# Will this change to a Trainium2 kernel pass its check?

The kernel runs 3 model parts in a row (mamba780, stable3, mt5d) on the 8 cores of one Trainium2 chip. It is written with Tile and Bass and kept as a source tree under src/, which a build step joins into one file. The check builds it, runs it in the instruction-level simulator with the race detector on, and compares the outputs with a reference. The source before the change passes.

## The change

~~~diff
--- a/src/mt5d/source.py
+++ b/src/mt5d/source.py
@@ -1,16 +1,11 @@
 from src.common.arena import BF16
 from src.mt5d import config as c
 class Source:
-    def __init__(self, g, p, tickets):
-        self.g, self.p, self.tickets, self.count, self.free, self.open = g, p, tickets, 0, {}, g.open
+    def __init__(self, g, p):
+        self.g, self.p, self.count, self.free = g, p, 0, {}
     def turn(self, engines):
         g, p = self.g, self.p
         nc, pe, act, dve = g.nc, g.pe, g.act, g.dve
-        if self.open is not g.open:
-            self.open, self.free, self.tickets = g.open, {}, ()
-        for ticket in self.tickets:
-            nc.tensor.wait_ge(*ticket)
-        self.tickets = ()
         for letter in engines:
             kt, side = self.count, self.count % 2
             ps = g.arena.bank(6 + side, BF16)[:, :c.MEM]
@@ -24,26 +19,26 @@
             self.free[side] = count.sem, count.up(copy(p.mt[:, kt, :], ps))
             self.count += 1
         g.finished(p.mem, p.mt, g.consts.ident, g.arena.pairs[3])
-def project(g, p, ready=()):
-    nc, pe, act, dve = g.nc, g.pe, g.act, g.dve
-    for ticket in ready:
-        nc.tensor.wait_ge(*ticket)
-    for half in range(2):
-        ps = g.arena.bank(6 + half)[:, :c.MEM // 2]
+    def keys(self, g, half):
+        p, nc, pe, act = self.p, g.nc, g.pe, g.act
+        ps = g.arena.bank(half)[:, :c.MEM // 2]
         cols = slice(c.MEM // 2 * half, c.MEM // 2 * (half + 1))
         for kt in range(c.KT):
             last = nc.tensor.matmul(ps, p.wck[:, kt, :], p.mt[:, kt, cols], start=kt == 0, stop=kt == c.KT - 1)
         done = pe.up(last)
         nc.scalar.wait_ge(pe.sem, done)
-        keys = act.up(nc.scalar.copy(p.ckt[:, cols], ps))
-    ps = g.arena.bank(7)[:, :c.MT * c.OWN].rearrange("p (m c) -> p m c", m=c.MT)
-    nc.tensor.wait_ge(act.sem, keys)
-    for m in range(c.MT):
-        for kt in range(c.KT):
-            last = nc.tensor.matmul(ps[:, m, :], p.mt[:, kt, 128 * m:128 * m + 128], p.wcv[:, kt, :], start=kt == 0, stop=kt == c.KT - 1)
-    done = pe.up(last)
-    nc.vector.wait_ge(pe.sem, done)
-    for i, cols in enumerate((slice(0, 64), slice(64, 96))):
-        dve.up(nc.vector.tensor_copy(p.cv[:, :, i, cols], ps[:, :, cols]))
-    g.finished(p.mt, p.wck, p.ckt, p.wcv, p.cv, g.arena.pairs[3])
+        act.up(nc.scalar.copy(p.ckt[:, cols], ps))
+        g.finished(p.mt, p.wck, p.ckt, g.arena.pairs[0])
+    def values(self):
+        g, p = self.g, self.p
+        nc, pe, act = g.nc, g.pe, g.act
+        ps = g.arena.bank(7)[:, :c.MT * c.OWN].rearrange("p (m c) -> p m c", m=c.MT)
+        for m in range(c.MT):
+            for kt in range(c.KT):
+                last = nc.tensor.matmul(ps[:, m, :], p.mt[:, kt, 128 * m:128 * m + 128], p.wcv[:, kt, :], start=kt == 0, stop=kt == c.KT - 1)
+        done = pe.up(last)
+        nc.scalar.wait_ge(pe.sem, done)
+        for i, cols in enumerate((slice(0, 64), slice(64, 96))):
+            act.up(nc.scalar.copy(p.cv[:, :, i, cols], ps[:, :, cols]))
+        g.finished(p.mt, p.wcv, p.cv, g.arena.pairs[3])
 
--- a/src/schedule.py
+++ b/src/schedule.py
@@ -55,7 +55,7 @@
     with g.section("mamba out"):
         finish.finish(g, m)
     x.gather(m.y0[:], m.y[:], "R p c -> S p R c")
-    nc.scalar.dma_start(out=by_core(outs[0][:, :]), in_=m.y0[:])
+    nc.gpsimd.dma_start(out=by_core(outs[0][:, :]), in_=m.y0[:])
     with g.section("turn b"):
         turns.turn("ADADADADAD")
 def stable(g, m, s, t, at, x, ins, outs, turns):
@@ -70,6 +70,7 @@
         turns.turn("DADAD")
         project.project(g, s, at, range(2, 5))
         v_loads = s_load.cache(g, s.v[:5], ins["stable3_v_past"])
+        nc.sync.wait_ge(g.pe.sem, at.h_read)
         s_load.out_weights(g, s, ins, at, at.pid)
         nc.sync.wait_ge(*own)
         nc.sync.wait_ge(g.dve.sem, at.h)
@@ -82,13 +83,19 @@
         for n in range(sc.THIRDS):
             scores.scores(g, s, at, turns, n)
             softmax.softmax(g, s, at, n)
-        values.new_weights(g, s, at)
         for n in range(sc.THIRDS):
             values.values(g, s, at, v_loads, n)
+        values.new_weights(g, s, at)
         values.finish(g, s, at)
+        nc.sync.wait_ge(g.pe.sem, at.scored)
+        t_load.rows(g, ins, "mem", t.mem)
+        t_load.heads(g, ins, at.pid, ("w_ck", "w_cv"), (t.wck, t.wcv))
     x.gather(s.every[:, :32 * sc.B].rearrange("p (r h b) -> p r h b", r=8, h=sc.HEADS), s.mix[:], "R p h b -> S p R h b")
+    src = source.Source(g, t)
+    with g.section("source"):
+        prepare.prepare(g, t)
+        src.turn("ADADAD")
     with g.section("head out"):
-        prepare.prepare(g, t)
         out.out(g, s, s.y_head, s.x_head, s.wo_head, 2, sc.HEAD_OUT)
         nc.sync.wait_ge(g.pe.sem, g.pe.n)
         t_load.heads(g, ins, at.pid, ("w_q", "w_k", "w_v"), (t.wq, t.wk, t.wv))
@@ -96,27 +103,23 @@
     with g.section("rest out"):
         out.out(g, s, s.y_rest, s.x_rest, s.wo_rest, 4, sc.REST_OUT)
     x.gather(t.rests[:], s.y_rest[:], "R p c -> S p R c")
-    nc.scalar.dma_start(out=by_core(outs[1][:, :768]), in_=t.x[:])
-    nc.scalar.dma_start(out=by_core(outs[1][:, 768:1536]), in_=t.rests[:, :, :sc.MID_OUT])
-    nc.scalar.dma_start(out=by_core(outs[1][:, 1536:]), in_=t.rests[:, :, sc.MID_OUT:])
-def decoder(g, t, at, x, ins, outs):
+    return src
+def decoder(g, t, at, x, ins, outs, src):
     nc = g.nc
     every1, every2 = (e[:].rearrange("p (r t) -> p r t", r=8) for e in (t.every1, t.every2))
     with g.section("own attention"):
         t_norm.norm(g, t, at, t.x, 0)
         nc.sync.wait_ge(g.pe.sem, g.pe.n)
-        mem = t_load.rows(g, ins, "mem", t.mem)
         own_attention.projections(g, t, at)
-        src = source.Source(g, t, mem)
+        src.keys(g, 0)
         own_attention.scores(g, t, at)
+        src.keys(g, 1)
         own_attention.mix(g, t, at)
-        t_load.heads(g, ins, at.pid, ("w_ck", "w_cv"), (t.wck, t.wcv))
         t_load.out_weights(g, ins, "w_o", t.wo)
         t_load.heads(g, ins, at.pid, ("w_cq",), (t.wcq,))
     x.gather(every1, t.mix[:], "R p t -> S p R t")
-    with g.section("source"):
-        src.turn("ADADAD")
-        source.project(g, t, src.free.values())
+    with g.section("source values"):
+        src.values()
     with g.section("cross attention"):
         halves = add_out.add_out(g, t, at, t.every1, t.wo, t.x, t.x1)
         t_norm.norm(g, t, at, t.x1, 1, halves)
@@ -143,6 +146,9 @@
         forward.activate(g, t, at)
         forward.parts(g, t, at)
     x.deal(t.every3[:], t.parts[:], "R p S c -> S p R c")
+    nc.sync.dma_start(out=by_core(outs[1][:, :768]), in_=t.x[:])
+    nc.sync.dma_start(out=by_core(outs[1][:, 768:1536]), in_=t.rests[:, :, :sc.MID_OUT])
+    nc.sync.dma_start(out=by_core(outs[1][:, 1536:]), in_=t.rests[:, :, sc.MID_OUT:])
     with g.section("last"):
         forward.finish(g, t)
     x.gather(t.last[:], t.y[:], "R p c -> S p R c")
@@ -150,10 +156,9 @@
 def run(g, m, s, t, x, ins, outs):
     at = SimpleNamespace(pb={})
     m.g_o = g.vectors.add(ins["mamba780_g_o"])
-    s.gain, s.bias = (g.vectors.add(ins["stable3_" + name]) for name in ("g_a", "b_a"))
     t.gains = [g.vectors.add(ins["mt5d_" + name]) for name in ("g_a", "g_c", "g_m")]
     turns = keys.Keys(g, s)
     mamba(g, m, s, at, x, ins, outs, turns)
-    stable(g, m, s, t, at, x, ins, outs, turns)
-    decoder(g, t, at, x, ins, outs)
+    src = stable(g, m, s, t, at, x, ins, outs, turns)
+    decoder(g, t, at, x, ins, outs, src)
 
--- a/src/stable3/load.py
+++ b/src/stable3/load.py
@@ -3,16 +3,16 @@
 def vectors(p, ins):
     def get(name):
         return ins["stable3_" + name]
-    loads = []
+    loads = [(p.gb, p.gb[:, i, :], get(name).rearrange("(p k) -> p k", k=c.KT)) for i, name in enumerate(("g_a", "b_a"))]
     for i, name in enumerate(("cos", "sin")):
         for s in range(2):
             loads.append((p.turn, p.turn[:, i, c.ROT * s:c.ROT * (s + 1)], get(name)[0:1, :].to_broadcast([c.B, c.ROT])))
     return loads
 def projections(g, p, ins):
     for i, tile in enumerate(p.w):
-        rows = slice(128 * c.GROUP * i, 128 * c.GROUP * (i + 1))
         for j, name in enumerate(("w_q", "w_k", "w_v")):
-            g.stream.load(tile, tile[:, :, c.OWN * j:c.OWN * (j + 1)], ins["stable3_" + name][rows, :].rearrange("(k p) c -> p k c", p=128))
+            rows = ins["stable3_" + name].rearrange("(p k) c -> p k c", k=c.KT)[:, c.GROUP * i:c.GROUP * (i + 1), :]
+            g.stream.load(tile, tile[:, :, c.OWN * j:c.OWN * (j + 1)], rows)
 def cache(g, tiles, source, start=0):
     tickets = []
     for first in range(c.IN_TILE * start, c.IN_TILE * len(tiles), c.IN_LOAD):
--- a/src/stable3/norm.py
+++ b/src/stable3/norm.py
@@ -6,6 +6,7 @@
     nc, k, act, dve, pool = g.nc, g.consts, g.act, g.dve, g.pool
     x = y0[:].rearrange("p r c -> p (r c)")
     at.sin = pool.up(nc.gpsimd.tensor_scalar(p.turn[:, 1, :c.ROT], p.turn[:, 1, :c.ROT], -1.0, None, Alu.mult))
+    at.gain = pool.up(nc.gpsimd.tensor_copy(p.gain[:], p.gb[:]))
     sums = dve.up(nc.vector.tensor_reduce(p.sums[:], x.rearrange("p (i c) -> p i c", i=3), Axis.X, Alu.add))
     nc.vector.wait_ge(dve.sem, sums)
     mean = dve.up(nc.vector.scalar_tensor_tensor(p.sums[:], p.sums[:], 1.0, p.weights[:], Alu.mult, Alu.mult, accum_out=p.mean[:]))
@@ -18,26 +19,27 @@
     log = act.up(nc.scalar.activation(p.log[:], p.var[:], Act.Ln, scale=1.0 / c.D, bias=k.eps6[:]))
     nc.scalar.wait_ge(act.sem, log)
     at.rstd = act.up(nc.scalar.activation(p.rstd[:], p.log[:], Act.Exp, scale=-0.5))
-    g.finished(y0, p.sums, p.weights, p.mean, p.h, p.sq, p.var, p.log, p.rstd, p.turn, k.eps6)
+    g.finished(y0, p.sums, p.weights, p.mean, p.h, p.sq, p.var, p.log, p.rstd, p.turn, p.gain, p.gb, k.eps6)
 def norm(g, p, at, y0):
-    nc, k, pe, act, dve = g.nc, g.consts, g.pe, g.act, g.dve
+    nc, k, pe, act, dve, pool = g.nc, g.consts, g.pe, g.act, g.dve, g.pool
     x = y0[:].rearrange("p r c -> p (r c)")
     nc.vector.wait_ge(act.sem, at.rstd)
-    for third, bank in enumerate((0, 1, 5)):
-        cols = slice(512 * third, 512 * third + 512)
-        h = at.h = dve.up(nc.vector.tensor_scalar(p.h[:, cols], x[:, cols], p.mean[:], p.rstd[:], Alu.add, Alu.mult))
-        nc.tensor.wait_ge(dve.sem, h)
+    for out, cols in ((slice(0, c.INNER), slice(0, c.INNER)), (slice(c.INNER, c.D), slice(0, c.REPEAT))):
+        at.h = dve.up(nc.vector.tensor_scalar(p.h[:, out], x[:, cols], p.mean[:], p.rstd[:], Alu.add, Alu.mult))
+    nc.tensor.wait_ge(dve.sem, at.h)
+    nc.vector.wait_ge(pool.sem, at.gain)
+    nc.scalar.wait_ge(pool.sem, at.gain)
+    for bank, tiles in ((0, range(0, 7)), (1, range(7, 13)), (5, range(13, c.KT))):
         ps = g.arena.bank(bank, BF16)
-        for i in range(4):
-            turned = nc.tensor.transpose(ps[:, 128 * i:128 * i + 128], p.h[:, 512 * third + 128 * i:512 * third + 128 * i + 128], k.ident[:])
-        done = pe.up(turned)
-        engine = nc.scalar if bank == 1 else nc.vector
-        engine.wait_ge(pe.sem, done)
-        for kt in [*range(4 * third, 4 * third + 4), *range(4 * third + 12, min(4 * third + 16, c.KT))]:
-            src, gain, bias = ps[:, 128 * (kt % 12 % 4) + 32:128 * (kt % 12 % 4) + 128], p.gain[:, kt:kt + 1], p.bias[:, kt:kt + 1]
+        for i, kt in enumerate(tiles):
+            turned = nc.tensor.transpose(ps[:, 128 * i:128 * i + 128], p.h[:, kt::c.KT], k.ident[:])
+        at.h_read = pe.up(turned)
+        (nc.scalar if bank == 1 else nc.vector).wait_ge(pe.sem, at.h_read)
+        for i, kt in enumerate(tiles):
+            src, gain, bias = ps[:, 128 * i + 32:128 * i + 128], p.gain[:, 0, kt:kt + 1], p.gain[:, 1, kt:kt + 1]
             if bank == 1:
                 at.ht_act = act.up(nc.scalar.activation(p.ht[:, kt, :], src, Act.Identity, scale=gain, bias=bias))
             else:
                 at.ht_dve = dve.up(nc.vector.tensor_scalar(p.ht[:, kt, :], src, gain, bias, Alu.mult, Alu.add))
-    g.finished(y0, p.mean, p.h, p.rstd, g.vectors.columns, p.ht, k.ident, g.arena.pairs[0], g.arena.pairs[2])
+    g.finished(y0, p.mean, p.h, p.rstd, p.gain, p.ht, k.ident, g.arena.pairs[0], g.arena.pairs[2])
 
--- a/src/stable3/plan.py
+++ b/src/stable3/plan.py
@@ -11,10 +11,10 @@
         self.w = [third.take(f"s_w{i}", [128, c.GROUP, 3 * c.OWN], BF16) for i in range(c.KT // c.GROUP)]
         take(first, "wo_head", [c.HEAD, 32, c.HEAD_OUT], BF16)
         take(first, "wo_rest", [c.HEAD, 32, c.REST_OUT], BF16)
-        take(second, "h", [128, c.INNER], BF16)
+        take(r.first.again(), "h", [128, c.D], BF16)
         take(second, "every", [c.HEAD, 32 * c.B + 32], BF16)
         for name, shape, dtype in (
-            ("turn", [c.B, 2, 2 * c.ROT], BF16),
+            ("gb", [128, 2, c.KT], BF16), ("gain", [128, 2, c.KT], F32), ("turn", [c.B, 2, 2 * c.ROT], BF16),
             ("sums", [128, 3], F32), ("weights", [128, 3], F32), ("mean", [128, 1], F32), ("sq", [128, 2], F32), ("var", [128, 1], F32),
             ("log", [128, 1], F32), ("rstd", [128, 1], F32),
             ("ht", [128, c.KT, c.B], BF16), ("qk", [c.B, 2, c.HEADS, c.HEAD], F32), ("swap", [c.B, 2, c.HEADS, 2, c.ROT], F32),
--- a/src/stable3/scores.py
+++ b/src/stable3/scores.py
@@ -12,8 +12,8 @@
             last = nc.tensor.matmul(bank[:, col:col + 4 * count], flat[:, chunk:chunk + 128], p.qb[:, done:done + count, pair, :],
                                     start=(pair % 16, j) == (0, 0), stop=(pair % 16, j) == (15, 4), skip_group_check=True)
             done += count
-    scored = pe.up(last)
-    nc.vector.wait_ge(pe.sem, scored)
+    at.scored = pe.up(last)
+    nc.vector.wait_ge(pe.sem, at.scored)
     for h in range(c.HEADS):
         quad = slice(32 * h, 32 * h + 32)
         at.st = dve.up(nc.vector.transpose(p.st[quad, n, :], bank[quad, :].rearrange("p (b s h) -> p h s b", s=4, h=4)[:, h]))
~~~

## Review

The diff moves loads, transposes and projections inside src/schedule.py and adds two sync waits there, while it drops several waits in src/mt5d/source.py. What does the order of sections, loads and waits look like in src/schedule.py up to the decoder before the change?

~~~text
$ cat -n src/schedule.py | sed -n '28,107p'
28	        at.late = g.stream.vectors("m_late", nc.sync, m_load.late(m, ins, at.pid))
29	        m_load.weights(g, m, ins, at, at.pid)
30	        at.rows = g.stream.vectors("rows", nc.sync, g.vectors.loads)
31	        g.stream.vectors("s_vectors", nc.sync, s_load.vectors(s, ins))
32	        s_load.cache(g, s.k, ins["stable3_k_past"])
33	        s_load.projections(g, s, ins)
34	        switch(g, LOG_EXP)
35	        at.ready = consts.build(g)
36	        at.cleared = links.clear(g, m)
37	        masks.masks(g, s, at)
38	        m_norm.norm(g, m, at)
39	        decay.steps(g, m, at)
40	        switch(g, EXP_TANH)
41	        conv.diagonals(g, m, at)
42	        at.pair = conv.conv(g, m, at, m.w_pair, at.w_pair, (3, 2), (4, 5))
43	        decay.fade(g, m, at)
44	        links.links(g, m, at)
45	        at.val = conv.conv(g, m, at, m.w_val, at.w_val, (0, 3), (6, 7))
46	        links.weighted(g, m, at)
47	        at.vectors = g.vectors.turn(g, at.rows, 2)
48	        gate.gate(g, m, at)
49	        mix.mix(g, m, at)
50	        mix.parts(g, m, at)
51	        switch(g, LOG_EXP)
52	    x.deal(m.every[:].bitcast(INT32), m.mine[:].bitcast(INT32), "R p S c -> S p R c")
53	    with g.section("turn a"):
54	        turns.turn("ADADADADAD")
55	    with g.section("mamba out"):
56	        finish.finish(g, m)
57	    x.gather(m.y0[:], m.y[:], "R p c -> S p R c")
58	    nc.scalar.dma_start(out=by_core(outs[0][:, :]), in_=m.y0[:])
59	    with g.section("turn b"):
60	        turns.turn("ADADADADAD")
61	def stable(g, m, s, t, at, x, ins, outs, turns):
62	    nc = g.nc
63	    with g.section("attention"):
64	        own = s_load.residual(g, s, m.y0, nc.gpsimd.partition_id())
65	        s_norm.stats(g, s, at, m.y0)
66	        turns.turn("DA")
67	        s_norm.norm(g, s, at, m.y0)
68	        turns.turn("ADA")
69	        project.project(g, s, at, range(0, 2))
70	        turns.turn("DADAD")
71	        project.project(g, s, at, range(2, 5))
72	        v_loads = s_load.cache(g, s.v[:5], ins["stable3_v_past"])
73	        s_load.out_weights(g, s, ins, at, at.pid)
74	        nc.sync.wait_ge(*own)
75	        nc.sync.wait_ge(g.dve.sem, at.h)
76	        v_loads += s_load.cache(g, s.v, ins["stable3_v_past"], 5)
77	        values.clear(g, s, at)
78	        project.keep_values(g, s, at)
79	        project.turn(g, s, at)
80	        queries.queries(g, s, at)
81	        softmax.new_scores(g, s, at)
82	        for n in range(sc.THIRDS):
83	            scores.scores(g, s, at, turns, n)
84	            softmax.softmax(g, s, at, n)
85	        values.new_weights(g, s, at)
86	        for n in range(sc.THIRDS):
87	            values.values(g, s, at, v_loads, n)
88	        values.finish(g, s, at)
89	    x.gather(s.every[:, :32 * sc.B].rearrange("p (r h b) -> p r h b", r=8, h=sc.HEADS), s.mix[:], "R p h b -> S p R h b")
90	    with g.section("head out"):
91	        prepare.prepare(g, t)
92	        out.out(g, s, s.y_head, s.x_head, s.wo_head, 2, sc.HEAD_OUT)
93	        nc.sync.wait_ge(g.pe.sem, g.pe.n)
94	        t_load.heads(g, ins, at.pid, ("w_q", "w_k", "w_v"), (t.wq, t.wk, t.wv))
95	    x.gather(t.x[:], s.y_head[:], "R p c -> S p R c")
96	    with g.section("rest out"):
97	        out.out(g, s, s.y_rest, s.x_rest, s.wo_rest, 4, sc.REST_OUT)
98	    x.gather(t.rests[:], s.y_rest[:], "R p c -> S p R c")
99	    nc.scalar.dma_start(out=by_core(outs[1][:, :768]), in_=t.x[:])
100	    nc.scalar.dma_start(out=by_core(outs[1][:, 768:1536]), in_=t.rests[:, :, :sc.MID_OUT])
101	    nc.scalar.dma_start(out=by_core(outs[1][:, 1536:]), in_=t.rests[:, :, sc.MID_OUT:])
102	def decoder(g, t, at, x, ins, outs):
103	    nc = g.nc
104	    every1, every2 = (e[:].rearrange("p (r t) -> p r t", r=8) for e in (t.every1, t.every2))
105	    with g.section("own attention"):
106	        t_norm.norm(g, t, at, t.x, 0)
107	        nc.sync.wait_ge(g.pe.sem, g.pe.n)
~~~

Cache loads for s.k and projections start inside the mamba part, and v loads sit at lines 72 to 76. The diff moves tile h to r.first.again() in src/stable3/plan.py. Which tiles share the regions first, second and third there, and in which order?

~~~text
$ cat -n src/stable3/plan.py | sed -n '1,60p'
1	from src.common.arena import BF16, F32
2	from src.stable3 import config as c
3	class Plan:
4	    def __init__(self, r):
5	        def take(region, name, shape, dtype):
6	            tensor = region.take("s_" + name, shape, dtype)
7	            setattr(self, name, tensor)
8	        keys, values, first, second, third = (x.again() for x in (r.keys, r.values, r.first, r.second, r.third))
9	        self.k = [keys.take(f"s_k{i}", [128, c.IN_TILE, c.ROW], BF16) for i in range(c.B // c.IN_TILE)]
10	        self.v = [values.take(f"s_v{i}", [128, c.IN_TILE, c.ROW], BF16) for i in range(c.B // c.IN_TILE)]
11	        self.w = [third.take(f"s_w{i}", [128, c.GROUP, 3 * c.OWN], BF16) for i in range(c.KT // c.GROUP)]
12	        take(first, "wo_head", [c.HEAD, 32, c.HEAD_OUT], BF16)
13	        take(first, "wo_rest", [c.HEAD, 32, c.REST_OUT], BF16)
14	        take(second, "h", [128, c.INNER], BF16)
15	        take(second, "every", [c.HEAD, 32 * c.B + 32], BF16)
16	        for name, shape, dtype in (
17	            ("turn", [c.B, 2, 2 * c.ROT], BF16),
18	            ("sums", [128, 3], F32), ("weights", [128, 3], F32), ("mean", [128, 1], F32), ("sq", [128, 2], F32), ("var", [128, 1], F32),
19	            ("log", [128, 1], F32), ("rstd", [128, 1], F32),
20	            ("ht", [128, c.KT, c.B], BF16), ("qk", [c.B, 2, c.HEADS, c.HEAD], F32), ("swap", [c.B, 2, c.HEADS, 2, c.ROT], F32),
21	            ("q", [c.B, c.OWN], BF16), ("v_new", [c.B, c.OWN], BF16), ("s_new", [c.B, c.HEADS], F32),
22	            ("qt", [c.HEAD, c.HEADS, c.B], BF16), ("shift", [c.HEAD, 320], BF16),
23	            ("new", [128, c.THIRDS], F32), ("top", [128, c.THIRDS], F32), ("shift_by", [128, c.THIRDS], F32), ("total", [128, c.THIRDS], F32),
24	            ("p_new", [128, c.THIRDS], F32), ("inverse", [128, c.THIRDS], F32),
25	            ("by_seq", [c.B, 32], F32),
26	            ("third", [c.B, c.THIRDS], F32),
27	            ("by_pair", [128, 32], F32),
28	            ("by_head", [128, c.HEADS], F32),
29	            ("x_head", [c.B, c.HEAD_OUT], BF16), ("x_rest", [c.B, c.REST_OUT], BF16),
30	        ):
31	            take(r.rest, name, shape, dtype)
32	        work = r.third.again()
33	        for name, shape, dtype in (
34	            ("product", [c.B, c.HEADS, c.HEAD], F32), ("s_spread", [c.B, c.HEADS, 32], F32), ("qb", [128, 12, c.B // 2, c.HEADS], BF16),
35	            ("st", [128, c.THIRDS, c.PAST], F32), ("e", [128, c.THIRDS, c.PAST], BF16), ("p", [128, c.THIRDS, c.PAST], BF16),
36	            ("pb", [128, c.THIRDS, c.LOW, 32, c.HEADS], BF16), ("p_spread", [128, c.THIRDS, 32], F32),
37	            ("new_diag", [c.B, c.HEADS, c.B], BF16), ("mix", [c.HEAD, c.HEADS, c.B], BF16),
38	            ("y_head", [c.B, c.HEAD_OUT], BF16), ("y_rest", [c.B, c.REST_OUT], BF16),
39	        ):
40	            take(work, name, shape, dtype)
41	        self.spare = work
~~~

The diff also names t.mem, t.wck and t.wcv, which now load inside the attention section, and the tile mt, which src.turn fills. In which regions does src/mt5d/plan.py, the sister of the plan in the diff, place them?

~~~text
$ cat -n src/mt5d/plan.py | sed -n '1,60p'
1	from src.common.arena import BF16, F32
2	from src.mt5d import config as c
3	class Plan:
4	    def __init__(self, r, spare):
5	        def take(region, name, shape, dtype):
6	            setattr(self, name, region.take("t_" + name, shape, dtype))
7	        keys, values = r.keys.again(), r.values.again()
8	        for name, shape in (
9	            ("wq", [128, c.KT, c.QK]), ("wk", [128, c.KT, c.QK]), ("wv", [128, c.KT, c.OWN]), ("wo", [c.OWN, 8, c.D]),
10	            ("mem", [128, c.MT, c.D]), ("wck", [128, c.KT, c.QK]), ("wcv", [128, c.KT, c.OWN]), ("wcq", [128, c.KT, c.QK]),
11	            ("wco", [c.OWN, 8, c.D]), ("wg", [128, c.KT, c.HID]), ("wu", [128, c.KT, c.HID]), ("wd", [128, c.HT, c.D]),
12	            ("x", [c.T, 8, c.OWN]), ("every1", [c.OWN, 8 * c.T]), ("every2", [c.OWN, 8 * c.T]),
13	            ("every3", [c.T, 8, c.OWN]), ("last", [c.T, 8, c.OWN]), ("rests", [c.T, 8, 224]),
14	        ):
15	            take(keys, name, shape, BF16)
16	        for name, shape in (
17	            ("qt", [128, 2, c.T]),
18	            ("v", [c.T, 2, c.OWN]),
19	            ("cv", [128, c.MT, 2, c.OWN]),
20	            ("hide", [c.T, 2, c.T]),
21	        ):
22	            take(spare, name, shape, BF16)
23	        for name, shape, dtype in (
24	            ("junk", [c.T, c.D], BF16), ("ssq", [c.T, 1], F32), ("log", [c.T, 1], F32), ("rstd", [c.T, 1], F32), ("rdiag", [c.T, c.T], F32),
25	            ("rb", [128, c.T], F32), ("xt", [128, c.KT, c.T], BF16), ("kt", [128, c.T], BF16),
26	            ("top", [c.T, 2], F32), ("tops", [c.T, 4], F32), ("bias", [c.T, 2], F32), ("total", [c.T, 2], F32), ("totals", [c.T, 4], F32), ("inverse", [c.T, 2], F32),
27	            ("e", [c.T, 2, c.T], BF16), ("p", [c.T, 2, c.T], BF16), ("pt", [c.T, 2 * c.T], BF16), ("mix", [c.OWN, c.T], BF16),
28	            ("mt", [128, c.KT, c.MEM], BF16), ("ckt", [128, c.MEM], BF16), ("ce", [c.T, 2, c.MEM], BF16), ("cp", [c.T, 2, c.MEM], BF16),
29	            ("cpt", [128, 2, c.MT * c.T], BF16), ("cmix", [c.OWN, c.T], BF16),
30	            ("x1", [c.T, c.D], BF16), ("x2", [c.T, c.D], BF16), ("x2_own", [c.T, c.OWN], BF16),
31	            ("gate", [128, c.HT, c.T], F32), ("act", [128, c.HT, c.T], F32), ("up", [128, c.HT, c.T], F32), ("hid", [128, c.HT, c.T], BF16),
32	            ("parts", [c.T, 8, c.OWN], BF16), ("y", [c.T, c.OWN], BF16),
33	        ):
34	            take(values, name, shape, dtype)
~~~

The plans show mem, wck and wcv in the keys region that holds s.k, mt in values over s.v, and h moving from second to the start of first, over wo_head. Following at.scored from the diff: in src/stable3/scores.py, what do the scores read and are all reads before the ticket?

~~~text
$ cat -n src/stable3/scores.py | sed -n '1,30p'
1	from src.stable3 import config as c
2	def scores(g, p, at, keys, n):
3	    nc, pe, dve = g.nc, g.pe, g.dve
4	    bank = g.arena.bank(2 + n)
5	    for ready in [*at.qb, *keys.turned.values()]:
6	        nc.tensor.wait_ge(*ready)
7	    for pair in range(16 * n, 16 * n + 16):
8	        flat = p.k[pair // 8][:].rearrange("p b x -> p (b x)")
9	        done = 0
10	        for j, (first, shifts) in enumerate(c.CUTS):
11	            count, chunk, col = len(shifts), 128 * (5 * (pair % 8) + j), 32 * (pair % 16) + 4 * first
12	            last = nc.tensor.matmul(bank[:, col:col + 4 * count], flat[:, chunk:chunk + 128], p.qb[:, done:done + count, pair, :],
13	                                    start=(pair % 16, j) == (0, 0), stop=(pair % 16, j) == (15, 4), skip_group_check=True)
14	            done += count
15	    scored = pe.up(last)
16	    nc.vector.wait_ge(pe.sem, scored)
17	    for h in range(c.HEADS):
18	        quad = slice(32 * h, 32 * h + 32)
19	        at.st = dve.up(nc.vector.transpose(p.st[quad, n, :], bank[quad, :].rearrange("p (b s h) -> p h s b", s=4, h=4)[:, h]))
20	    g.finished(p.qb, p.st, *p.k[2 * n:2 * n + 2], g.arena.pairs[1 + n // 2])
~~~

The new early loads go through g.stream or nc.sync by way of t_load.rows and t_load.heads, and g.finished hands tiles back. How does the stream class in src/common/stream.py issue and wait?

~~~text
$ grep -rnE . src/common/stream.py
1:DEPTH = 8
2:class Stream:
3:    def __init__(self, tc):
4:        self.tc, self.nc = tc, tc.nc
5:        self.ring = [tc.alloc_semaphore(f"load{i}") for i in range(DEPTH)]
6:        self.counts, self.issued, self.done = [0] * DEPTH, 0, None
7:    def enter(self, done):
8:        self.counts, self.done = [0] * DEPTH, done
9:    def load(self, tensor, out, source):
10:        slot = self.issued % DEPTH
11:        sem = self.ring[slot]
12:        if self.counts[slot]:
13:            self.nc.sync.wait_ge(sem, self.counts[slot])
14:        self.nc.sync.dma_start(out=out, in_=source).then_inc(sem, 16)
15:        self.issued += 1
16:        self.counts[slot] += 16
17:        self.done[(sem, self.counts[slot])] = [tensor[:]]
18:        return sem, self.counts[slot]
19:    def vectors(self, name, engine, loads, *sources):
20:        sem, count = self.tc.alloc_semaphore(name), 16 * len(loads)
21:        for _, out, source in loads:
22:            engine.dma_start(out=out, in_=source).then_inc(sem, 16)
23:        self.done[(sem, count)] = [t[:] for t in {id(t): t for t in [*sources, *(t for t, _, _ in loads)]}.values()]
24:        return sem, count
~~~

The diff drops s.gain and s.bias from g.vectors and replaces them by gb and gain, and it takes first.again(). Where in src is again() used, and where are the names gain, bias and at.h used?

~~~text
$ grep -rnE 'def again|\.again\(\)|\bat\.h\b|Region\(|^    ?[A-Z_, ]*\bKT\b|INNER|REPEAT|\.gain\b|\.bias\b|vectors\.(add|turn|columns|loads)|finished\(self|\.open\b|tickets|rows\(g|every\b' src
src/main.py:29:        inboxes = [m.every, m.y0, s.every, t.x, t.rests, t.every1, t.every2, t.every3, t.last]
src/stable3/norm.py:13:    for i, span in enumerate((slice(0, c.REPEAT), slice(c.REPEAT, c.INNER))):
src/stable3/norm.py:28:        h = at.h = dve.up(nc.vector.tensor_scalar(p.h[:, cols], x[:, cols], p.mean[:], p.rstd[:], Alu.add, Alu.mult))
src/stable3/norm.py:37:            src, gain, bias = ps[:, 128 * (kt % 12 % 4) + 32:128 * (kt % 12 % 4) + 128], p.gain[:, kt:kt + 1], p.bias[:, kt:kt + 1]
src/stable3/norm.py:42:    g.finished(y0, p.mean, p.h, p.rstd, g.vectors.columns, p.ht, k.ident, g.arena.pairs[0], g.arena.pairs[2])
src/stable3/config.py:3:INNER, REPEAT = 1536, 1024
src/stable3/values.py:8:    pool.up(nc.gpsimd.memset(p.every[:, 32 * c.B:], 0.0))
src/stable3/values.py:9:    g.finished(p.pb, p.every)
src/stable3/values.py:22:def values(g, p, at, tickets, n):
src/stable3/values.py:28:            nc.tensor.wait_ge(*tickets[b // c.IN_LOAD])
src/stable3/plan.py:8:        keys, values, first, second, third = (x.again() for x in (r.keys, r.values, r.first, r.second, r.third))
src/stable3/plan.py:14:        take(second, "h", [128, c.INNER], BF16)
src/stable3/plan.py:15:        take(second, "every", [c.HEAD, 32 * c.B + 32], BF16)
src/stable3/plan.py:32:        work = r.third.again()
src/stable3/load.py:17:    tickets = []
src/stable3/load.py:21:        tickets.append(g.stream.load(tile, tile[:, at:at + c.IN_LOAD, :], rows))
src/stable3/load.py:22:    return tickets
src/stable3/load.py:24:    return bass.ds(pid * c.HEAD_OUT, c.HEAD_OUT), bass.ds(pid * c.MID_OUT + 768, c.MID_OUT), bass.ds(pid * c.TAIL_OUT + c.INNER, c.TAIL_OUT)
src/stable3/out.py:8:        last = nc.tensor.matmul(ps, p.every[:, c.B * i:c.B * i + 128], weights[:, i, :], start=i == 0, stop=i == 31)
src/stable3/out.py:12:    g.finished(p.every, weights, y, x, g.arena.pairs[bank // 2])
src/stable3/keys.py:5:        self.g, self.p, self.count, self.free, self.turned, self.open = g, p, 0, [None, None], {}, None
src/stable3/keys.py:9:        if self.open is not g.open:
src/stable3/keys.py:10:            self.open, self.free, self.turned = g.open, [None, None], {}
src/mamba780/config.py:4:INNER = 3072
src/mamba780/gate.py:21:    g.finished(p.w_z, p.xt, p.gate, p.gate_tanh, p.sg, p.sgo, g.vectors.columns, p.rb, g.arena.pairs[2])
src/mamba780/plan.py:6:        work = r.values.again()
src/mamba780/plan.py:10:        first, second = r.first.again(), r.second.again()
src/mamba780/plan.py:34:        take(inbox, "every", [128, 8, c.PART], BF16)
src/mamba780/finish.py:8:    sq = dve.up(nc.vector.tensor_reduce(p.sq[:], p.every[:, :, c.OUT:].bitcast(F32).rearrange("p r c -> p (r c)"), Axis.X, Alu.add))
src/mamba780/finish.py:10:    log = act.up(nc.scalar.activation(p.sq_log[:], p.sq[:], Act.Ln, scale=1.0 / c.INNER, bias=k.eps5[:]))
src/mamba780/finish.py:14:        last = nc.tensor.matmul(ps, k.ident[:], p.every[:, r, :c.OUT], start=r == 0, stop=r == 7)
src/mamba780/finish.py:19:    g.finished(p.every, p.sq, p.sq_log, p.r2, p.y, p.x_own, k.ident, k.eps5, g.arena.pairs[0])
src/mamba780/load.py:16:        (p.taps, p.taps[:, c.OWN:], get(ins, "taps")[:, c.INNER:]),
src/mamba780/load.py:25:    at.w_pair = g.stream.load(p.w_pair, p.w_pair[:], u[:, :, c.INNER:])
src/schedule.py:30:        at.rows = g.stream.vectors("rows", nc.sync, g.vectors.loads)
src/schedule.py:47:        at.vectors = g.vectors.turn(g, at.rows, 2)
src/schedule.py:52:    x.deal(m.every[:].bitcast(INT32), m.mine[:].bitcast(INT32), "R p S c -> S p R c")
src/schedule.py:75:        nc.sync.wait_ge(g.dve.sem, at.h)
src/schedule.py:89:    x.gather(s.every[:, :32 * sc.B].rearrange("p (r h b) -> p r h b", r=8, h=sc.HEADS), s.mix[:], "R p h b -> S p R h b")
src/schedule.py:108:        mem = t_load.rows(g, ins, "mem", t.mem)
(81 lines in all)
~~~

The scores read p.k only on the tensor engine and take their ticket after the last pair. The region sizes and the section code are open. Where do m.y0 and the inboxes lie, and who defines section, finished and Region?

~~~text
$ grep -rnE 'def (section|finished|again|take|bank|up|residual|rows|heads|out_weights|gather|projections|scores|mix|prepare)\b|Region|inbox|y0|FIRST|SECOND|add_instruction|add_dep' src
src/main.py:29:        inboxes = [m.every, m.y0, s.every, t.x, t.rests, t.every1, t.every2, t.every3, t.last]
src/main.py:32:        cc = stack.enter_context(tc.collective(replica_groups=ALL, shared_outs=[i[:] for i in inboxes], sems=len(inboxes)))
src/stable3/norm.py:5:def stats(g, p, at, y0):
src/stable3/norm.py:7:    x = y0[:].rearrange("p r c -> p (r c)")
src/stable3/norm.py:21:    g.finished(y0, p.sums, p.weights, p.mean, p.h, p.sq, p.var, p.log, p.rstd, p.turn, k.eps6)
src/stable3/norm.py:22:def norm(g, p, at, y0):
src/stable3/norm.py:24:    x = y0[:].rearrange("p r c -> p (r c)")
src/stable3/norm.py:42:    g.finished(y0, p.mean, p.h, p.rstd, g.vectors.columns, p.ht, k.ident, g.arena.pairs[0], g.arena.pairs[2])
src/stable3/plan.py:5:        def take(region, name, shape, dtype):
src/stable3/scores.py:2:def scores(g, p, at, keys, n):
src/stable3/load.py:11:def projections(g, p, ins):
src/stable3/load.py:25:def out_weights(g, p, ins, at, pid):
src/stable3/load.py:31:def residual(g, p, y0, pid):
src/stable3/load.py:32:    flat = y0[32:].rearrange("p r c -> p (r c)")
src/stable3/load.py:37:    ], y0)
src/mamba780/mix.py:5:def mix(g, p, at):
src/mamba780/plan.py:7:        def take(region, name, shape, dtype):
src/mamba780/plan.py:33:        inbox = r.values.again(55040)
src/mamba780/plan.py:34:        take(inbox, "every", [128, 8, c.PART], BF16)
src/mamba780/plan.py:35:        take(inbox, "y0", [128, 8, c.OUT], BF16)
src/schedule.py:57:    x.gather(m.y0[:], m.y[:], "R p c -> S p R c")
src/schedule.py:58:    nc.scalar.dma_start(out=by_core(outs[0][:, :]), in_=m.y0[:])
src/schedule.py:64:        own = s_load.residual(g, s, m.y0, nc.gpsimd.partition_id())
src/schedule.py:65:        s_norm.stats(g, s, at, m.y0)
src/schedule.py:67:        s_norm.norm(g, s, at, m.y0)
src/common/section.py:4:    def up(self, instruction):
src/common/section.py:13:    def section(self, name):
src/common/section.py:15:    def finished(self, *tensors):
src/common/arena.py:5:class Region:
src/common/arena.py:8:    def again(self, skip=0):
src/common/arena.py:9:        return Region(self.arena, self.start + skip, self.end)
src/common/arena.py:10:    def take(self, name, shape, dtype, owner=None):
src/common/arena.py:27:            setattr(self, name, Region(self, start, end))
src/common/arena.py:29:    def bank(self, i, dtype=F32):
src/common/consts.py:7:        def take(name, shape, dtype):
src/common/exchange.py:5:    def gather(self, every, mine, pattern):
src/mt5d/own_attention.py:6:def projections(g, p, at):
src/mt5d/own_attention.py:23:def scores(g, p, at):
src/mt5d/own_attention.py:39:def mix(g, p, at):
src/mt5d/plan.py:5:        def take(region, name, shape, dtype):
(46 lines in all)
~~~

The diff inserts src.keys(g, 0) on bank 0 and src.keys(g, 1) on bank 1 between the steps of own_attention. Which PSUM banks do projections, scores and mix write, and which engines read them?

~~~text
$ cat -n src/mt5d/own_attention.py | sed -n '1,80p'
1	from concourse import mybir
2	from src.common.arena import BF16
3	from src.mt5d import config as c
4	from src.mt5d.norm import project, queries, spread
5	Act, Alu, Axis = mybir.ActivationFunctionType, mybir.AluOpType, mybir.AxisListType
6	def projections(g, p, at):
7	    nc, k, pe, act, dve = g.nc, g.consts, g.pe, g.act, g.dve
8	    q = project(g, p, at, p.wq, 3)
9	    keys = project(g, p, at, p.wk, 4)
10	    ps = g.arena.bank(5)[:c.T, :c.OWN]
11	    for kt in range(c.KT):
12	        last = nc.tensor.matmul(ps, p.xt[:, kt, :], p.wv[:, kt, :], start=kt == 0, stop=kt == c.KT - 1)
13	    v = pe.up(last)
14	    spread(g, p, at)
15	    queries(g, p, at, q, 3)
16	    nc.vector.wait_ge(pe.sem, keys)
17	    at.kt = dve.up(nc.vector.tensor_tensor(p.kt[:], g.arena.bank(4)[:, :c.T], p.rb[:], Alu.mult))
18	    nc.scalar.wait_ge(pe.sem, v)
19	    nc.scalar.wait_ge(act.sem, at.rstd)
20	    for i, cols in enumerate((slice(0, 64), slice(64, 96))):
21	        at.v = act.up(nc.scalar.activation(p.v[:, i, cols], ps[:, cols], Act.Copy, scale=p.rstd[:]))
22	    g.finished(p.wq, p.wk, p.wv, p.xt, p.qt, p.kt, p.v, p.rb, p.rstd, *g.arena.pairs[1:3])
23	def scores(g, p, at):
24	    nc, k, pe, act, dve = g.nc, g.consts, g.pe, g.act, g.dve
25	    ps = g.arena.bank(6)[:c.T, :2 * c.T].rearrange("p (i r) -> p i r", i=2)
26	    nc.tensor.matmul(ps, k.ident[:c.T, :c.T], p.hide[:], start=True, stop=False, skip_group_check=True)
27	    nc.tensor.wait_ge(dve.sem, at.kt)
28	    for i in range(2):
29	        last = nc.tensor.matmul(ps[:, i, :], p.qt[:, i, :], p.kt[:], start=False, stop=i == 1, skip_group_check=True)
30	    scored = pe.up(last)
31	    nc.vector.wait_ge(pe.sem, scored)
32	    top = dve.up(nc.vector.tensor_reduce(p.top[:], ps, Axis.X, Alu.max))
33	    nc.vector.wait_ge(dve.sem, top)
34	    bias = dve.up(nc.vector.tensor_scalar(p.bias[:], p.top[:], -c.SCALE, None, Alu.mult))
35	    nc.scalar.wait_ge(dve.sem, bias)
36	    for i in range(2):
37	        at.e = act.up(nc.scalar.activation(p.e[:, i, :], ps[:, i, :], Act.Exp, bias=p.bias[:, i:i + 1], scale=c.SCALE, accum_out=p.total[:, i:i + 1]))
38	    g.finished(p.hide, p.qt, p.kt, p.top, p.bias, p.e, p.total, k.ident, g.arena.pairs[3])
39	def mix(g, p, at):
40	    nc, k, pe, act, dve = g.nc, g.consts, g.pe, g.act, g.dve
41	    nc.vector.wait_ge(act.sem, at.e)
42	    inverse = dve.up(nc.vector.reciprocal(p.inverse[:], p.total[:]))
43	    nc.vector.wait_ge(dve.sem, inverse)
44	    pt = g.arena.bank(7, BF16)[:c.T, :2 * c.T]
45	    for i in range(2):
46	        scaled = dve.up(nc.vector.tensor_scalar(p.p[:, i, :], p.e[:, i, :], p.inverse[:, i:i + 1], None, Alu.mult))
47	        nc.tensor.wait_ge(dve.sem, scaled)
48	        last = nc.tensor.transpose(pt[:, c.T * i:c.T * i + c.T], p.p[:, i, :], k.ident[:c.T, :c.T])
49	    turned = pe.up(last)
50	    nc.vector.wait_ge(pe.sem, turned)
51	    copied = dve.up(nc.vector.tensor_copy(p.pt[:], pt))
52	    nc.tensor.wait_ge(dve.sem, copied)
53	    nc.tensor.wait_ge(act.sem, at.v)
54	    mix = g.arena.bank(3)[:c.OWN, :c.T]
55	    for i in range(2):
56	        last = nc.tensor.matmul(mix, p.v[:, i, :], p.pt[:, c.T * i:c.T * i + c.T], start=i == 0, stop=i == 1)
57	    mixed = pe.up(last)
58	    nc.vector.wait_ge(pe.sem, mixed)
59	    dve.up(nc.vector.tensor_copy(p.mix[:], mix))
60	    g.finished(p.e, p.total, p.inverse, p.p, p.pt, p.v, p.mix, k.ident, g.arena.pairs[1], g.arena.pairs[3])
~~~

The own_attention listing names banks 3 to 7; the banks of src/mt5d/norm.py remain open, and y0 sits in values behind every, in the inbox that starts at skip 55040. The diff runs new_weights after the three values calls. In src/stable3/values.py, which banks, tiles and waits do new_weights, values and finish share?

~~~text
$ cat -n src/stable3/values.py | sed -n '1,72p'
1	from concourse import mybir
2	from src.stable3 import config as c
3	Alu = mybir.AluOpType
4	def clear(g, p, at):
5	    nc, pe, pool = g.nc, g.pe, g.pool
6	    nc.gpsimd.wait_ge(pe.sem, at.qkv)
7	    at.pb_zero = pool.up(nc.gpsimd.memset(p.pb[:], 0.0))
8	    pool.up(nc.gpsimd.memset(p.every[:, 32 * c.B:], 0.0))
9	    g.finished(p.pb, p.every)
10	def new_weights(g, p, at):
11	    nc, k, pe, dve = g.nc, g.consts, g.pe, g.dve
12	    shape = [128, c.THIRDS, 32]
13	    nc.vector.wait_ge(dve.sem, at.p_new)
14	    spread = dve.up(nc.vector.tensor_tensor(p.p_spread[:], p.by_pair[:].unsqueeze(1).to_broadcast(shape), p.p_new[:].unsqueeze(2).to_broadcast(shape), Alu.mult))
15	    nc.tensor.wait_ge(dve.sem, spread)
16	    ps = g.arena.bank(1)[:c.B, :c.HEADS]
17	    done = pe.up(nc.tensor.matmul(ps, p.p_spread[:].rearrange("p n i -> p (n i)"), p.by_head[:], start=True, stop=True))
18	    nc.vector.wait_ge(pe.sem, done)
19	    shape = [c.B, c.HEADS, c.B]
20	    at.new_diag = dve.up(nc.vector.tensor_tensor(p.new_diag[:], k.ident32[:c.B, :c.B].unsqueeze(1).to_broadcast(shape), ps.unsqueeze(2).to_broadcast(shape), Alu.mult))
21	    g.finished(p.p_spread, p.by_pair, p.p_new, p.by_head, p.new_diag, k.ident32, g.arena.pairs[0])
22	def values(g, p, at, tickets, n):
23	    nc, pe, dve = g.nc, g.pe, g.dve
24	    mix = g.arena.bank(5)[:, :c.HEADS * c.B].rearrange("p (b h) -> p b h", h=c.HEADS)
25	    nc.tensor.wait_ge(dve.sem, at.pb[n])
26	    for b in range(32 * n, 32 * n + 32):
27	        if b % c.IN_LOAD == 0:
28	            nc.tensor.wait_ge(*tickets[b // c.IN_LOAD])
29	        flat = p.v[b // c.IN_TILE][:].rearrange("p b x -> p (b x)")
30	        for s in range(c.LOW):
31	            first, edge = c.ROW * (b % c.IN_TILE) + c.HEAD * s, (b % c.IN_LOAD, s) == (c.IN_LOAD - 1, c.LOW - 1)
32	            cols = c.HEAD if edge else 128
33	            last = nc.tensor.matmul(mix[:cols, b, :], flat[:, first:first + cols], p.pb[:, n, s, b % 32, :],
34	                                    start=(b, s) == (0, 0), stop=False, skip_group_check=True)
35	    pe.up(last)
36	    g.finished(p.pb, *p.v[2 * n:2 * n + 2], g.arena.pairs[2])
37	def finish(g, p, at):
38	    nc, pe, act, dve = g.nc, g.pe, g.act, g.dve
39	    mix = g.arena.bank(5)[:c.HEAD, :c.HEADS * c.B].rearrange("p (b h) -> p b h", h=c.HEADS)
40	    nc.tensor.wait_ge(dve.sem, at.new_diag)
41	    for h in range(c.HEADS):
42	        last = nc.tensor.matmul(mix[:, :, h], p.v_new[:, c.HEAD * h:c.HEAD * h + c.HEAD], p.new_diag[:, h, :], start=False, stop=h == 3, skip_group_check=True)
43	    done = pe.up(last)
44	    nc.vector.wait_ge(pe.sem, done)
45	    dve.up(nc.vector.tensor_copy(p.mix[:].rearrange("p h b -> p b h"), mix))
46	    g.finished(p.v_new, p.new_diag, p.mix, g.arena.pairs[2])
~~~

The diff puts src.keys on banks 0 and 1 in the section that begins with t_norm.norm, from whose module own_attention imports. In src/mt5d/norm.py, who reads banks 0 and 1, and does the tensor engine wait for those readers before src.keys?

~~~text
$ cat -n src/mt5d/norm.py | sed -n '1,75p'
1	from concourse import mybir
2	from src.common.arena import BF16
3	from src.mt5d import config as c
4	Act, Alu = mybir.ActivationFunctionType, mybir.AluOpType
5	def norm(g, p, at, x, which, halves=()):
6	    nc, k, pe, act, dve = g.nc, g.consts, g.pe, g.act, g.dve
7	    flat = x[:] if len(x.shape) == 2 else x[:].rearrange("p r c -> p (r c)")
8	    for ready in halves:
9	        nc.scalar.wait_ge(*ready)
10	    squares = act.up(nc.scalar.activation(p.junk[:], flat, Act.Square, accum_out=p.ssq[:]))
11	    nc.scalar.wait_ge(act.sem, squares)
12	    log = act.up(nc.scalar.activation(p.log[:], p.ssq[:], Act.Ln, scale=1.0 / c.D, bias=k.eps6[:c.T]))
13	    nc.scalar.wait_ge(act.sem, log)
14	    rstd = at.rstd = act.up(nc.scalar.activation(p.rstd[:], p.log[:], Act.Exp, scale=-0.5))
15	    for half in range(2):
16	        ps = g.arena.bank(half, BF16)[:, :3 * c.T]
17	        if halves:
18	            nc.tensor.wait_ge(*halves[half])
19	        for i in range(3):
20	            kt = 3 * half + i
21	            last = nc.tensor.transpose(ps[:, c.T * i:c.T * i + c.T], flat[:, 128 * kt:128 * kt + 128], k.ident[:c.T, :c.T])
22	        done = pe.up(last)
23	        nc.vector.wait_ge(pe.sem, done)
24	        gain = p.gains[which][:, 3 * half:3 * half + 3].unsqueeze(2).to_broadcast([128, 3, c.T])
25	        at.xt = dve.up(nc.vector.tensor_tensor(p.xt[:, 3 * half:3 * half + 3, :], ps.rearrange("p (k t) -> p k t", k=3), gain, Alu.mult))
26	    nc.vector.wait_ge(act.sem, rstd)
27	    diag = dve.up(nc.vector.tensor_scalar(p.rdiag[:], k.ident32[:c.T, :c.T], p.rstd[:], None, Alu.mult))
28	    at.diag = diag
29	    g.finished(x, p.junk, p.ssq, p.log, p.rstd, p.xt, g.vectors.columns, p.rdiag, k.ident, k.ident32, k.eps6, g.arena.pairs[0])
30	def spread(g, p, at):
31	    nc, k, pe, dve = g.nc, g.consts, g.pe, g.dve
32	    ps = g.arena.bank(2)[:, :c.T]
33	    nc.tensor.wait_ge(dve.sem, at.diag)
34	    done = pe.up(nc.tensor.matmul(ps, k.ones32[:c.T, :], p.rdiag[:], start=True, stop=True))
35	    nc.vector.wait_ge(pe.sem, done)
36	    at.rb = dve.up(nc.vector.tensor_copy(p.rb[:], ps))
37	    g.finished(p.rdiag, p.rb, k.ones32, g.arena.pairs[1])
38	def project(g, p, at, weights, bank, ready=()):
39	    nc, pe, dve = g.nc, g.pe, g.dve
40	    for ticket in ready:
41	        nc.tensor.wait_ge(*ticket)
42	    nc.tensor.wait_ge(dve.sem, at.xt)
43	    ps = g.arena.bank(bank)[:, :c.T]
44	    for kt in range(c.KT):
45	        last = nc.tensor.matmul(ps, weights[:, kt, :], p.xt[:, kt, :], start=kt == 0, stop=kt == c.KT - 1)
46	    done = pe.up(last)
47	    g.finished(weights, p.xt, g.arena.pairs[bank // 2])
48	    return done
49	def queries(g, p, at, done, bank):
50	    nc, pe, dve = g.nc, g.pe, g.dve
51	    ps = g.arena.bank(bank)[:, :c.T]
52	    nc.vector.wait_ge(pe.sem, done)
53	    nc.vector.wait_ge(dve.sem, at.rb)
54	    for i in range(2):
55	        half = slice(64 * i, 64 * i + 64)
56	        at.qt = dve.up(nc.vector.tensor_tensor(p.qt[half, i, :], ps[half], p.rb[half], Alu.mult))
57	    g.finished(p.qt, p.rb, g.arena.pairs[bank // 2])
~~~

Project waits for at.xt and spread for at.diag, so banks 0 and 1 are read before src.keys; in src/stable3/values.py bank 1 serves new_weights alone. Open: the outs[0] transfer reads m.y0 in the values region, now on the gpsimd queue. In src/stable3/load.py, which queue does residual use, and what do out_weights write?

~~~text
$ cat -n src/stable3/load.py | sed -n '11,40p'
11	def projections(g, p, ins):
12	    for i, tile in enumerate(p.w):
13	        rows = slice(128 * c.GROUP * i, 128 * c.GROUP * (i + 1))
14	        for j, name in enumerate(("w_q", "w_k", "w_v")):
15	            g.stream.load(tile, tile[:, :, c.OWN * j:c.OWN * (j + 1)], ins["stable3_" + name][rows, :].rearrange("(k p) c -> p k c", p=128))
16	def cache(g, tiles, source, start=0):
17	    tickets = []
18	    for first in range(c.IN_TILE * start, c.IN_TILE * len(tiles), c.IN_LOAD):
19	        tile, at = tiles[first // c.IN_TILE], first % c.IN_TILE
20	        rows = source[first:first + c.IN_LOAD].rearrange("b h (hi lo) e -> (h hi) b (lo e)", lo=c.LOW)
21	        tickets.append(g.stream.load(tile, tile[:, at:at + c.IN_LOAD, :], rows))
22	    return tickets
23	def out_columns(pid):
24	    return bass.ds(pid * c.HEAD_OUT, c.HEAD_OUT), bass.ds(pid * c.MID_OUT + 768, c.MID_OUT), bass.ds(pid * c.TAIL_OUT + c.INNER, c.TAIL_OUT)
25	def out_weights(g, p, ins, at, pid):
26	    rows = ins["stable3_w_o"].rearrange("(k p) c -> p k c", p=c.HEAD)
27	    head, mid, tail = out_columns(pid)
28	    at.wo_head = g.stream.load(p.wo_head, p.wo_head[:], rows[:, :, head])
29	    at.wo_rest = [g.stream.load(p.wo_rest, p.wo_rest[:, :, :c.MID_OUT], rows[:, :, mid]),
30	                  g.stream.load(p.wo_rest, p.wo_rest[:, :, c.MID_OUT:], rows[:, :, tail])]
31	def residual(g, p, y0, pid):
32	    flat = y0[32:].rearrange("p r c -> p (r c)")
33	    return g.stream.vectors("s_own", g.nc.gpsimd, [
34	        (p.x_head, p.x_head[:], flat[:, bass.ds(pid * c.HEAD_OUT, c.HEAD_OUT)]),
35	        (p.x_rest, p.x_rest[:, :c.MID_OUT], flat[:, bass.ds(pid * c.MID_OUT + 768, c.MID_OUT)]),
36	        (p.x_rest, p.x_rest[:, c.MID_OUT:], flat[:, bass.ds(pid * c.TAIL_OUT, c.TAIL_OUT)]),
37	    ], y0)
~~~

The engine functions of the listings end in g.finished, and transfers of outs stand outside sections. What do src/common/section.py, src/common/arena.py and src/common/stream.py do on entering a section and at a region's end?

~~~text
$ grep -rnE 'self\.(tc|arena|touched|end|start|done|stream|at|next|used|pairs|open|nc)\b.*=|Region\(|raise|assert|tile_critical|critical|regions|def |with |yield|setattr|alloc|enter\(|pool|wait_ge|overlap|dep' src/common
src/common/section.py:2:    def __init__(self, tc, name):
src/common/section.py:3:        self.sem, self.n = tc.alloc_semaphore(name), 0
src/common/section.py:4:    def up(self, instruction):
src/common/section.py:9:    def __init__(self, tc, arena, consts, vectors, stream):
src/common/section.py:10:        self.tc, self.nc, self.arena, self.consts, self.vectors, self.stream = tc, tc.nc, arena, consts, vectors, stream
src/common/section.py:11:        self.pe, self.act, self.dve, self.pool = (Count(tc, n) for n in ("pe", "act", "dve", "pool"))
src/common/section.py:12:        self.open = None
src/common/section.py:13:    def section(self, name):
src/common/section.py:15:    def finished(self, *tensors):
src/common/section.py:16:        for count in (self.pe, self.act, self.dve, self.pool):
src/common/section.py:20:    def __init__(self, program, name):
src/common/section.py:21:        self.program, self.done = program, {}
src/common/section.py:22:        self.guard = program.tc.tile_critical(name=name, done=self.done)
src/common/section.py:23:    def __enter__(self):
src/common/section.py:25:        for count in (p.pe, p.act, p.dve, p.pool):
src/common/section.py:28:        p.stream.enter(self.done)
src/common/section.py:31:    def __exit__(self, *error):
src/common/arena.py:6:    def __init__(self, arena, start, end):
src/common/arena.py:7:        self.arena, self.start, self.end, self.at = arena, start, end, start
src/common/arena.py:8:    def again(self, skip=0):
src/common/arena.py:9:        return Region(self.arena, self.start + skip, self.end)
src/common/arena.py:10:    def take(self, name, shape, dtype, owner=None):
src/common/arena.py:15:        assert at + count <= self.end, f"{name}: {at + count - self.end} bytes too many"
src/common/arena.py:16:        self.at = at + count
src/common/arena.py:17:        tensor = self.arena.nc.alloc_sbuf_tensor_at(name, list(shape), dtype, offset=self.arena.base + at)
src/common/arena.py:22:    def __init__(self, nc, stack):
src/common/arena.py:23:        self.nc = nc
src/common/arena.py:27:            setattr(self, name, Region(self, start, end))
src/common/arena.py:28:        self.pairs = [nc.alloc_psum_tensor(f"pair{i}", [128, 1024], F32) for i in range(4)]
src/common/arena.py:29:    def bank(self, i, dtype=F32):
src/common/stream.py:3:    def __init__(self, tc):
src/common/stream.py:4:        self.tc, self.nc = tc, tc.nc
src/common/stream.py:5:        self.ring = [tc.alloc_semaphore(f"load{i}") for i in range(DEPTH)]
src/common/stream.py:6:        self.counts, self.issued, self.done = [0] * DEPTH, 0, None
src/common/stream.py:7:    def enter(self, done):
src/common/stream.py:8:        self.counts, self.done = [0] * DEPTH, done
src/common/stream.py:9:    def load(self, tensor, out, source):
src/common/stream.py:13:            self.nc.sync.wait_ge(sem, self.counts[slot])
src/common/stream.py:14:        self.nc.sync.dma_start(out=out, in_=source).then_inc(sem, 16)
src/common/stream.py:17:        self.done[(sem, self.counts[slot])] = [tensor[:]]
(64 lines in all)
~~~

src/common/stream.py resets counts on entering a section, and src/common/arena.py asserts each region's end. The region sizes and how tile_critical orders overlapping memory stay open. Residual uses the gpsimd queue. The region end of rest, stable3 projection waits and prepare's banks stay open. Does the check pass?

## Verdict

1. The change loads mem, wck and wcv over the keys region that holds s.k, during attention. Scores read p.k on the tensor engine (src/stable3/scores.py 7-15); sync now waits for at.scored, the ticket of the last third, so the overwrite is ordered.
2. Tile h moves into first, over wo_head. The sync wait on at.h_read, taken after the last transpose, stands before out_weights. The wait on at.h still follows both reads of y0 in norm on the vector engine before v loads from tile 5.
3. src.keys writes banks 0 and 1. Norm reads them on the vector engine; project waits for at.xt (src/mt5d/norm.py 42), and own attention uses banks 2 to 7.
4. new_weights uses bank 1 and values bank 5; finish still waits for at.new_diag, so the swapped order keeps its ticket.
5. The norm's order is row 20p+kt in h, gain, bias and weights alike, given 2560 columns. Seven transposes fill 7*128*2 = 1792 bytes of a bank. Gain is guarded by at.gain on both readers.
6. The tensor engine's wait loop for the tickets of mem is dropped from the code; the turn of mem stands in a later section than its load, as before the change, and Stream.load records each load in self.done.
7. Open: the end of rest with gb and gain added, the waits in the stable3 projection, prepare's banks, and how the outs[0] transfer is ordered before v overwrites y0. These weigh most but are likely covered, so the kernel likely passes.

Forecast: passes.

## The check

~~~text
tile_stack_mamba780_stable3_mt5d.py: 42 modules, 1461 lines
Relative error of output 0 in the simulator: 3.768e-03
Relative error of output 1 in the simulator: 4.821e-03
Relative error of output 2 in the simulator: 7.801e-03
1 passed
~~~

## What the pass rests on

The kernel passed, and the three outputs stayed within 7.801e-03 of the reference. The new early loads of mem, wck and wcv write keys-region memory that s.k holds for the scores. Is the sync wait on at.scored what keeps these loads from the reads in src/stable3/scores.py, lines 7 to 15?

The sync wait on at.scored in src/schedule.py guards the keys region: t.mem, t.wck and t.wcv are placed over s.k, and the scores matmuls of all three thirds read s.k on the tensor engine. The stream's ring waits order loads only behind earlier loads, and the wait on at.h precedes the scores. Without this wait the loads have no order with the reads, so the race detector should report a data race between a load on the sync queue and a tensor engine read.

~~~diff
--- a/src/schedule.py
+++ b/src/schedule.py
@@ -87,7 +87,6 @@
             values.values(g, s, at, v_loads, n)
         values.new_weights(g, s, at)
         values.finish(g, s, at)
-        nc.sync.wait_ge(g.pe.sem, at.scored)
         t_load.rows(g, ins, "mem", t.mem)
         t_load.heads(g, ins, at.pid, ("w_ck", "w_cv"), (t.wck, t.wcv))
     x.gather(s.every[:, :32 * sc.B].rearrange("p (r h b) -> p r h b", r=8, h=sc.HEADS), s.mix[:], "R p h b -> S p R h b")
~~~

The check should fail with a RaceCondition from the race detector: a load of mem, wck or wcv on the sync queue writes bytes of an s.k tile that the tensor engine reads unordered.

~~~text
tile_stack_mamba780_stable3_mt5d.py: 42 modules, 1460 lines
E   concourse.bass_interp.WorkerRaceCondition: Worker process crashed during simulation: 1 (exit code 1), 2 (exit code 1), 3 (exit code 1), 4 (exit code 1), 5 (exit code 1), 6 (exit code 1), 7 (exit code 1), 8 (exit code 1)
E   Worker 1 raised bass_rust.RaceCondition: Single-core race (core 0)
E   WRITE(timed_kernel/t_mem_222) without proper synchronization with prior op READ(timed_kernel/s_k1_156) which is PE instruction #587, but this WRITE is only synchronized with PE instructions through #381. The current op is SDMA packets on HWDGE queue of SP (qSPDynamicHW) engines 0,1,2,3,4,5,6,7,8,9,10,11,12,13,14,15 (#61 on engine 0).
E   Prior Instruction I-1420 :  PE Matmult out=[dt.float32@pair1_set+408:[[1024, 128], [1, 8]]] in=[dt.bfloat16@timed_kernel/s_qb_208_set+1968:[[2304, 128], [192, 2], [1, 4]], dt.bfloat16@timed_kernel/s_k1_156_set+3072:[[5120, 128], [1, 128]]] start_tensor_calc=False stop_tensor_calc=False tile_size=(128, 128) tile_position=(0, 0)  layer=timed_kernel
E   Current Instruction I-2095 :  SP DMACopy wait:S[pe]>=42 out=[dt.bfloat16@timed_kernel/t_mem_222_set:[[3840, 128], [768, 5], [1, 768]]] in=[dt.bfloat16@mt5d_mem_set:[[768, 128], [98304, 5], [1, 768]]] queue=qSPDynamicHW mode=Copy oob_is_err=True cce_op=AluOpType.bypass single_packet=False ant_dge_precooked=True  update:S[load7]+=16 layer=timed_kernel
E   Prior READ AP: PhysicalAccessPattern(ap=[[5120, 128], [1, 128]], offset=3072, dtype=dt.bfloat16, dynamic_ap_info=None, memref='timed_kernel/s_k1_156', memsetref='timed_kernel/s_k1_156_set', shape_register=None, bass_ap=None)
E   Current WRITE AP: PhysicalAccessPattern(ap=[[3840, 128], [768, 5], [1, 768]], offset=0, dtype=dt.bfloat16, dynamic_ap_info=None, memref='timed_kernel/t_mem_222', memsetref='timed_kernel/t_mem_222_set', shape_register=None, bass_ap=None)
E   Shadow view of prior READ:508
E   Shadow view of current WRITE:1248
E   Prior Instruction Traceback:
E     File "test_sim_stack_mamba780_stable3_mt5d.py", line 1161, in test_tile_stack_mamba780_stable3_mt5d
E       _rtest()
E     File "test_sim_stack_mamba780_stable3_mt5d.py", line 867, in test_tile_stack_mamba780_stable3_mt5d
E       _ret = tile_stack_mamba780_stable3_mt5d_kernel(tc, ins, outs)
E     File "src/main.py:33, in tile_stack_mamba780_stable3_mt5d_kernel
E       schedule__run(g, m, s, t, common_exchange__Exchange(cc), ins, outs)
E     File "src/schedule.py:161, in schedule__run
E       src = schedule__stable(g, m, s, t, at, x, ins, outs, turns)
E     File "src/schedule.py:84, in schedule__stable
E       stable3_scores__scores(g, s, at, turns, n)
E     File "src/stable3/scores.py:12, in stable3_scores__scores
E       last = nc.tensor.matmul(bank[:, col:col + 4 * count], flat[:, chunk:chunk + 128], p.qb[:, done:done + count, pair, :],
E   Current Instruction Traceback:
E     File "test_sim_stack_mamba780_stable3_mt5d.py", line 1161, in test_tile_stack_mamba780_stable3_mt5d
E       _rtest()
E     File "test_sim_stack_mamba780_stable3_mt5d.py", line 867, in test_tile_stack_mamba780_stable3_mt5d
E       _ret = tile_stack_mamba780_stable3_mt5d_kernel(tc, ins, outs)
E     File "src/main.py:33, in tile_stack_mamba780_stable3_mt5d_kernel
E       schedule__run(g, m, s, t, common_exchange__Exchange(cc), ins, outs)
E     File "src/schedule.py:161, in schedule__run
E       src = schedule__stable(g, m, s, t, at, x, ins, outs, turns)
E     File "src/schedule.py:90, in schedule__stable
E       mt5d_load__rows(g, ins, "mem", t.mem)
E     File "src/mt5d/load.py:19, in mt5d_load__rows
E       return [g.stream.load(tile, tile[:], ins["mt5d_" + name].rearrange("(k p) c -> p k c", p=128))]
E     File "src/common/stream.py:14, in load
E       self.nc.sync.dma_start(out=out, in_=source).then_inc(sem, 16)
E   caused by RuntimeError: in instruction I-2095: OpDebugInfo(OpDebugInfoData { op_name: None, tensorizer_id: None, filename: Some("tile_stack_mamba780_stable3_mt5d.py"), lineno: Some(136), bass_funcname: Some("common_stream__Stream.load"), kernel_name: Some("test_tile_stack_mamba780_stable3_mt5d:timed_kernel"), 
E   (The other workers' errors are in this exception's `raised`, and on stderr.)
1 failed
~~~

## Why

In src/mt5d/plan.py and src/stable3/plan.py, t.mem and the s.k tiles are both taken from the keys region. The changed src/schedule.py loads t.mem on the sync queue inside attention, after a wait on pe for at.scored, the ticket that src/stable3/scores.py last takes in the third of its three calls. With that wait the kernel passed. Without it, worker 1 raised RaceCondition: the write of t_mem was synchronized with the tensor engine only through instruction 381, while matmul 587 read s_k1. The runs do not isolate the wait on at.h_read, the new banks or the other moves.

In these runs, the load of t.mem over s.k, issued in the same section as the score matmuls, held behind a sync wait on their last pe ticket and raced without it.

Read before the verdict: src/schedule.py:28-107, src/stable3/plan.py:1-60, src/mt5d/plan.py:1-60, src/stable3/scores.py:1-30, src/mt5d/own_attention.py:1-80, src/stable3/values.py:1-72, src/mt5d/norm.py:1-75, src/stable3/load.py:11-40.
